# Will this change to a Trainium2 kernel pass its check?

The kernel runs 3 model parts in a row (pythia, phi, minicpm) on the 8 cores of one Trainium2 chip. It is written with Tile and Bass and kept as a source tree under src/, which a build step joins into one file. The check builds it, runs it in the instruction-level simulator with the race detector on, and compares the outputs with a reference. The source before the change passes.

## The change

~~~diff
--- a/src/common/exchange.py
+++ b/src/common/exchange.py
@@ -102,9 +102,9 @@
 def scatter_columns(exchange, name, recv, mine, arrive=True, after=None):
     exchange.broadcast(name, [(recv, mine)], after=after, rearrange="R p S n -> S p R n")
     return exchange.arrive(name, recv) if arrive else None
-def scatter_rows(exchange, name, recv, mine, each, after=None):
+def scatter_rows(exchange, name, recv, mine, each, after=None, arrive=True):
     exchange.broadcast(name, [(recv, mine)], after=after, rearrange="R (S i) f -> S (R i) f", sizes={"i": each})
-    return exchange.arrive(name, recv)
+    return exchange.arrive(name, recv) if arrive else None
 def gather_rows(exchange, name, recv, mine):
     exchange.broadcast(name, [(recv, mine)], repeat="R p f -> S (R p) f")
     return exchange.arrive(name, recv)
--- a/src/minicpm/mix.py
+++ b/src/minicpm/mix.py
@@ -52,8 +52,7 @@
     return [env.whole(name, 0)[:], env.whole(name, 1)[:, 0:P]]
 def run(env, beside, behind_mix, behind_x2):
     apply_w_uv(env)
-    send_mix(env)
-    behind_mix()
+    behind_mix(send_mix(env))
     load_tables(env, "silu")
     beside()
     clear_gate_slots(env)
--- a/src/phi/down.py
+++ b/src/phi/down.py
@@ -2,11 +2,10 @@
 from src.common.base import ALU, AX
 from src.common.evacuate import add, copy
 from src.common.partials import sum_cores
-from src.common.pipeline import copied
 from src.common.vectors import add_to_residual
 from src.common.weave import Woven
 from src.phi.attention import mix_values, transpose_p, turn_mix
-from src.phi.config import BEFORE, BEHIND, CHUNKS, CW, JT, LATE, N_CORES, NL, P, PARTS, REST, RUNS, SHARED, TOKS, TT, TW
+from src.phi.config import BEFORE, BEHIND, CHUNKS, CW, D, JT, LATE, N_CORES, NL, P, PARTS, REST, RUNS, SHARED, TOKS, TW
 from src.phi.exchanges import scatter_head, scatter_tokens, send_rows
 def part_of(c):
     return next((part, c - c0) for part, (c0, c1) in PARTS.items() if c0 <= c < c1)
@@ -34,6 +33,7 @@
     acc = [env.bank("sums0", [P, CW]) for _ in range(CHUNKS)]
     steps = [(j, c) for j in range(JT) for c in range(CHUNKS)]
     mlp = Woven([lambda j=j, c=c: hidden_products(env, acc[c][:], 0, c, j, j + 1, first=0) for j, c in steps]).run
+    prepare_residual(env, 0)
     mlp(8)
     transpose_p(env, 0)
     mlp(3)
@@ -42,23 +42,21 @@
     mix_values(env, 0)
     mlp(2)
     mix_values(env, 1)
-    prepare_residual(env)
-    env.rank(env.dve)
+    prepare_residual(env, 1)
     mlp(5)
     turn_mix(env, 0)
     mlp(4)
     turn_mix(env, 1)
     mlp()
-    partial = env.numbered("partial", 0)
     for c0, c1 in SHARED:
         rest_products(env, 0, [(acc[c][:], c) for c in range(c0, c1)], start=False)
         for c in range(c0, c1):
             mix_products(env, acc[c][:], 0, c, stop=True)
-            copy(env.dve if c % 2 else env.act, chunk(partial, c), acc[c][:])
-    add_residual(env, 0, env.dve)
-    scatter_head(env, partial)
-def chunk(tile, c):
-    return tile[:, c * CW : (c + 1) * CW]
+            take(env, 0, c, acc[c][:])
+    scatter_head(env, env.numbered("partial", 0))
+def take(env, tt, c, acc):
+    out = env.numbered("partial", tt)[:, c * CW : (c + 1) * CW]
+    return add(env.dve, out, acc, out)
 def second_tile(env, c0, c1, banks=None):
     tt, chunks, (part, _) = 1, range(c0, c1), part_of(c0)
     partial, banks = env.numbered("partial", 1), banks or [env.bank("sums1", [P, CW]) for _ in chunks]
@@ -69,13 +67,14 @@
                 rest_products(env, tt, [(bank[:], c) for bank, c in zip(banks, chunks)], start=True)
             mix_products(env, acc, tt, c)
             return hidden_products(env, acc, tt, c, 0, JT, last=JT - 1)
-        return copied(env, fill, acc, chunk(partial, c), [banks[n]])
+        return fill, lambda: [take(env, tt, c, acc)], [banks[n]]
     steps = [step(n) for n in range(len(chunks))]
     read = [env.hid, env.numbered("mixT", tt), *weights(env, part)]
-    env.pipeline.run(steps, len(steps), [env.act], [partial], name=f"phi_down_{c0}", read=read)
-def prepare_residual(env):
-    for tt in range(TT):
-        add_to_residual(env, env.total[tt][:], env.xres[:, tt, :], env.bsum[:])
+    env.pipeline.run(steps, len(steps), [env.dve], [partial], name=f"phi_down_{c0}", read=read)
+def prepare_residual(env, tt):
+    partial = env.numbered("partial", tt)
+    env.pool.memset(partial[:], 0.0)
+    add_to_residual(env, partial[:, bass.ds(env.rank(env.pool) * NL, NL)], env.xres[:, tt, :], env.bsum[:])
 def sum_head(env):
     sum_cores(env.dve, env.head[:], env.recvh[:], None, env.two[:], env.exchange.arrivals_only)
 def fold_matrices(env):
@@ -104,13 +103,11 @@
     second_tile(env, *BEFORE[1])
 def run_behind(env, bank, accs):
     second_tile(env, *BEHIND, [bank])
-    finish_tile(env, 0, accs, env.dve)
+    finish_tile(env, 0, accs, env.act)
 def run_late(env, bank):
     second_tile(env, *LATE, [bank])
-    add_residual(env, 1, env.pool)
-def add_residual(env, tt, engine):
-    own = env.numbered("partial", tt)[:, bass.ds(env.rank(engine) * NL, NL)]
-    add(engine, own, own, env.numbered("total", tt)[:])
-def send_second_tile(env):
-    scatter_tokens(env, 1)
+def send_second_tile(env, mixed):
+    scatter_tokens(env, 1, columns=slice(0, LATE[0] * CW), after=mixed, arrive=False)
+def send_last_chunk(env):
+    scatter_tokens(env, 1, columns=slice(LATE[0] * CW, D))
 
--- a/src/phi/exchanges.py
+++ b/src/phi/exchanges.py
@@ -1,6 +1,6 @@
 from src.common.exchange import scatter_columns, scatter_rows
 from src.common.handover import Rows
-from src.phi.config import FROM, N_CORES, P, RUNS, TOKS, TT
+from src.phi.config import D, FROM, N_CORES, P, RUNS, TOKS, TT
 NAMES = ("head", *(f"{what}{tt}" for what in ("sum", "out") for tt in range(TT)), "next")
 def buffers(env):
     env.rows = [Rows(env, f"rows{tt}", tt * P + first, P - first) for tt, first in enumerate(FROM)]
@@ -8,10 +8,10 @@
 def scatter_head(env, partial):
     mine = partial[0 : env.recvh.shape[0]].rearrange("p (r n) -> p r n", r=N_CORES)
     scatter_columns(env.exchange, "head", env.recvh[:], mine)
-def scatter_tokens(env, tt, after=None):
+def scatter_tokens(env, tt, columns=slice(0, D), after=None, arrive=True):
     rows = TOKS[tt] * N_CORES
-    recv, partial = env.recv[0:rows], env.numbered("partial", tt)[P - rows : P]
-    scatter_rows(env.exchange, f"sum{tt}", recv, partial, TOKS[tt], after=after)
+    recv, partial = env.recv[0:rows, columns], env.numbered("partial", tt)[P - rows : P, columns]
+    scatter_rows(env.exchange, f"sum{tt}", recv, partial, TOKS[tt], after=after, arrive=arrive)
 def send_rows(env, tt):
     rows, mine = env.rows[tt], env.numbered("mine", tt)
     parts = [mine[32 * g : 32 * g + TOKS[tt], :] for g in range(RUNS)]
--- a/src/phi/plan.py
+++ b/src/phi/plan.py
@@ -63,9 +63,7 @@
     hold(DOWN, SUMMED, mixT1=[P, 3, P]),
     hold(DOWN, DOWN, F32, inverse=[P, TT, HL]),
     hold(DOWN, TRAVEL, late=True, partial0=[P, D]),
-    hold(LAST, STORED, late=True, partial1=[P, D]),
-    hold(DOWN, DOWN, F32, total0=[P, NL]),
-    hold(DOWN, SUMMED, F32, late=True, total1=[P, NL]),
+    hold(DOWN, STORED, late=True, partial1=[P, D]),
     hold(LAST, TRAVEL, late=True, head=[HEAD, NL]),
     hold(LAST, LAST, F32, two=[HEAD, 2, NL]),
     hold(TRAVEL, SCORES, late=True, mine0=[P, TW]),
--- a/src/pythia/loads.py
+++ b/src/pythia/loads.py
@@ -6,7 +6,7 @@
     tile = env.numbered("x", i)
     return Load([tile], [(tile[:, a:b], env.ins["x"][i * P : (i + 1) * P, a:b]) for a, b in zip(edges, edges[1:])])
 def first_loads(env):
-    return [x_pieces(env, 0, (0, 1024, D)), x_pieces(env, 1, (0, SPLIT, D))]
+    return [x_pieces(env, 0, (0, 1536, D)), x_pieces(env, 1, (0, SPLIT, D))]
 def angles(env):
     tokens = lambda name: env.ins[name][:, :].rearrange("(i p) e -> p i e", p=P)
     return [Load([], [(env.angles[:, j], tokens(name)) for j, name in enumerate(("cos", "sin"))])]
--- a/src/schedule.py
+++ b/src/schedule.py
@@ -122,15 +122,19 @@
     stream.run("minicpm_gate_up_load4", gate_up([4]) + minicpm_loads.first_down_loads(three))
     minicpm_attention.run_context(three)
     enter("minicpm.mix")
+    def behind_mix(mixed):
+        stream.run("minicpm_mix_down_loads", minicpm_loads.mix_down_loads(three), exchange.mark())
+        phi_down.send_second_tile(two, mixed)
     def behind_x2():
-        phi_down.send_second_tile(two)
-        stream.run("minicpm_last_down_loads", minicpm_loads.last_down_loads(three), exchange.mark())
+        gate = exchange.mark()
+        phi_down.send_last_chunk(two)
+        stream.run("minicpm_last_down_loads", minicpm_loads.last_down_loads(three), gate)
         one.rows[2].store(one, ROW)
         two.rows[0].store(two, ROW)
     minicpm_mix.run(
         three,
         lambda: phi_down.run_late(two, three.ps[phi_plan.LATE_BANK]),
-        lambda: stream.run("minicpm_mix_down_loads", minicpm_loads.mix_down_loads(three), exchange.mark()),
+        behind_mix,
         behind_x2,
     )
     enter("minicpm.ffn")
~~~

## Review

The diff adds an arrive flag to scatter_rows and splits the sum1 exchange into two broadcasts. From the first hunk, in src/common/exchange.py: how do broadcast and mark count semaphores and order their sends?

~~~text
$ cat -n src/common/exchange.py | sed -n '1,80p'
1	from contextlib import ExitStack
2	from concourse import bass
3	from src.common.base import ENG, GROUPS, N_CORES
4	from src.common.order import no_wait, wait_for
5	from src.common.routes import seats
6	class Block:
7	    def __init__(self, names, buffers, sent=1, alternate=False):
8	        self.names, self.buffers, self.sent, self.alternate = list(names), list(buffers), sent, alternate
9	class Exchange:
10	    def __init__(self, tc):
11	        self.tc, self.nc, self.stack, self.cc, self.waiting = tc, tc.nc, ExitStack(), None, ()
12	    def open(self, block):
13	        self.close()
14	        names = block.names
15	        self.cc = self.stack.enter_context(self.tc.collective(
16	            replica_groups=GROUPS, shared_outs=block.buffers, sems=len(names) + block.sent,
17	            alternate_barrier_sems=block.alternate,
18	        ))
19	        sems = list(self.cc.sems)
20	        self.sents = sems[len(names) :]
21	        self.slots = dict(zip(names, sems))
22	        self.coming, self.rooted = dict.fromkeys(names, 0), dict.fromkeys(names, 0)
23	        self.triggers, self.waiting = [], set(names)
24	        self.forget_sent()
25	    def close(self):
26	        assert not self.waiting, f"nobody waits for {sorted(self.waiting)}"
27	        self.stack.close()
28	        self.cc = None
29	    def forget_sent(self):
30	        self.sources, self.broadcasts, self.pieces = [], 0, 0
31	    @property
32	    def sent(self):
33	        return self.sents[0] if self.sents else None
34	    def settle(self, seat=None, blocking=False):
35	        assert seat or not self.pieces
36	        count = self.broadcasts * self.nc.gpsimd.remote_dma_broadcast_local_sem_inc
37	        count += self.pieces * seat.engines(seat.rank, 0) if seat and seat.rank else 0
38	        self.cc.wait_inc(self.sent, count, acquire_for_writing=self.sources, block_collective=blocking)
39	    def next_sent(self):
40	        self.sents.pop(0)
41	        self.forget_sent()
42	    def broadcast(self, name, parts, sizes=None, after=None, **word):
43	        for dst, mine in parts:
44	            self.coming[name] += self.cc.remote_dma_broadcast_einops(
45	                dst, mine, remote_sem=self.slots[name], local_sem=self.sent, sizes=sizes, **word
46	            )
47	            if after is not None:
48	                wait_for(self.tc, self.cc.last_trigger.ins, after, "goes first")
49	            self.triggers.append(self.cc.last_trigger)
50	            self.sources.append(mine)
51	            self.broadcasts += 1
52	    def mark(self):
53	        return self.nc.gpsimd.nop()
54	    def send(self, name, seat, target, pairs):
55	        to, mask = seat.chip[target], seat.mask(seat.rank, target)
56	        for dst, mine in pairs:
57	            self.cc.remote_dma(
58	                dst, mine, remote_sem=self.slots[name], local_sem=self.sent, pid=to.pnc, routing_id=to.rid,
59	                dma_engine_mask=mask,
60	            )
61	    def settle_last(self):
62	        for seat in seats(self.tc, ENG.Pool):
63	            self.settle(seat, blocking=True)
64	    def to_root(self, routes):
65	        for name, pieces, _ in routes:
66	            self.rooted[name] += len(pieces(0))
67	            self.pieces += len(pieces(0))
68	            self.sources += [mine for _, mine in pieces(0)]
69	            self.waiting.remove(name)
70	        for seat in seats(self.tc, ENG.Pool):
71	            for name, pieces, buffer in routes:
72	                if seat.rank:
73	                    self.send(name, seat, 0, pieces(seat.rank))
74	                else:
75	                    engines = sum(seat.engines(r, 0) for r in range(1, N_CORES))
76	                    self.cc.wait_inc(self.slots[name], self.rooted[name] * engines, acquire=[buffer])
77	    def to_root_fused(self, name, pieces, buffer, inc):
78	        self.waiting.remove(name)
79	        for seat in seats(self.tc, ENG.Pool):
80	            if seat.rank == 0:
~~~

Lines 42-51 add each broadcast to coming[name], place after on the trigger, and append the source; arrive was not shown. What does arrive in lines 81-112 wait for and acquire, and does anything reset coming?

~~~text
$ cat -n src/common/exchange.py | sed -n '81,115p'
81	                self.cc.wait_inc(self.slots[name], inc, acquire=[buffer])
82	                continue
83	            to = seat.chip[0]
84	            there = lambda dst: bass.Dst(dst, rid=to.rid, pnc=to.pnc, write_sem=self.slots[name].sem)
85	            self.cc.remote_dma_fused([
86	                bass.RemoteDMATransfer(dma_engine_mask=mask, srcs=[bass.Src(mine)], dsts=[there(dst)])
87	                for dst, mine, mask in pieces(seat.rank)
88	            ])
89	    def swap(self, name, pieces, buffer):
90	        self.waiting.remove(name)
91	        for seat in seats(self.tc, ENG.Pool):
92	            mate = seat.rank ^ 1
93	            self.send(name, seat, mate, pieces(seat.rank))
94	            self.cc.wait_inc(self.slots[name], seat.engines(mate, seat.rank), acquire=[buffer])
95	    def arrive(self, name, *buffers):
96	        self.waiting.remove(name)
97	        return self.cc.wait_inc(self.slots[name], self.coming.pop(name), acquire=list(buffers))
98	    def arrivals_only(self, reader):
99	        return no_wait(self.tc, reader, self.triggers, "the arrivals cover the data")
100	    def store(self, queue, rank, out, src, row=None):
101	        queue.dma_start(out=out, in_=src, cond=rank == 0, max_dma_last_dim=row)
102	def scatter_columns(exchange, name, recv, mine, arrive=True, after=None):
103	    exchange.broadcast(name, [(recv, mine)], after=after, rearrange="R p S n -> S p R n")
104	    return exchange.arrive(name, recv) if arrive else None
105	def scatter_rows(exchange, name, recv, mine, each, after=None):
106	    exchange.broadcast(name, [(recv, mine)], after=after, rearrange="R (S i) f -> S (R i) f", sizes={"i": each})
107	    return exchange.arrive(name, recv)
108	def gather_rows(exchange, name, recv, mine):
109	    exchange.broadcast(name, [(recv, mine)], repeat="R p f -> S (R p) f")
110	    return exchange.arrive(name, recv)
111	def gather_columns(exchange, name, recv, mine, runs):
112	    by_core = recv.rearrange("p (c r f) -> p c r f", c=runs, r=N_CORES)
113	    exchange.broadcast(name, [(by_core, mine)], repeat="R p c f -> S p c R f")
114	    return exchange.arrive(name, recv)
~~~

Lines 95-97 show that arrive waits for the summed count, which it pops from coming, and acquires the buffers passed. Next comes src/phi/down.py, which the diff changes most. Who finishes sum1, which buffers does it read, and how do head, total and partial relate in lines 50-115?

~~~text
$ cat -n src/phi/down.py | sed -n '44,118p'
44	    mix_values(env, 1)
45	    prepare_residual(env)
46	    env.rank(env.dve)
47	    mlp(5)
48	    turn_mix(env, 0)
49	    mlp(4)
50	    turn_mix(env, 1)
51	    mlp()
52	    partial = env.numbered("partial", 0)
53	    for c0, c1 in SHARED:
54	        rest_products(env, 0, [(acc[c][:], c) for c in range(c0, c1)], start=False)
55	        for c in range(c0, c1):
56	            mix_products(env, acc[c][:], 0, c, stop=True)
57	            copy(env.dve if c % 2 else env.act, chunk(partial, c), acc[c][:])
58	    add_residual(env, 0, env.dve)
59	    scatter_head(env, partial)
60	def chunk(tile, c):
61	    return tile[:, c * CW : (c + 1) * CW]
62	def second_tile(env, c0, c1, banks=None):
63	    tt, chunks, (part, _) = 1, range(c0, c1), part_of(c0)
64	    partial, banks = env.numbered("partial", 1), banks or [env.bank("sums1", [P, CW]) for _ in chunks]
65	    def step(n):
66	        c, acc = chunks[n], banks[n][:]
67	        def fill():
68	            if n == 0:
69	                rest_products(env, tt, [(bank[:], c) for bank, c in zip(banks, chunks)], start=True)
70	            mix_products(env, acc, tt, c)
71	            return hidden_products(env, acc, tt, c, 0, JT, last=JT - 1)
72	        return copied(env, fill, acc, chunk(partial, c), [banks[n]])
73	    steps = [step(n) for n in range(len(chunks))]
74	    read = [env.hid, env.numbered("mixT", tt), *weights(env, part)]
75	    env.pipeline.run(steps, len(steps), [env.act], [partial], name=f"phi_down_{c0}", read=read)
76	def prepare_residual(env):
77	    for tt in range(TT):
78	        add_to_residual(env, env.total[tt][:], env.xres[:, tt, :], env.bsum[:])
79	def sum_head(env):
80	    sum_cores(env.dve, env.head[:], env.recvh[:], None, env.two[:], env.exchange.arrivals_only)
81	def fold_matrices(env):
82	    for tt, tok in enumerate(TOKS):
83	        select, rows = env.numbered("select", tt), tok * N_CORES
84	        env.dve.memset(select[:], 0.0)
85	        with env.nc.allow_low_precision("sums of one-hot rows are exact"):
86	            same = env.ident[0:rows, 0:rows].rearrange("p (r t) -> p t r", t=tok)
87	            env.dve.tensor_reduce(out=select[0:rows, 0:tok], in_=same, axis=AX.X, op=ALU.add)
88	def finish_tile(env, tt, accs, engine):
89	    rows, mine, at = TOKS[tt] * N_CORES, env.numbered("mine", tt), 0
90	    recv, select = env.recv[0:rows], env.numbered("select", tt)[0:rows]
91	    for acc in accs:
92	        end = at + acc.shape[1]
93	        for g in range(RUNS):
94	            part = recv[:, g * TW + at : g * TW + end]
95	            env.exchange.arrivals_only(env.mm(acc[32 * g : 32 * g + 32, :], select, part, start=True))
96	        copy(engine, mine[:, at:end], acc)
97	        at = end
98	    send_rows(env, tt)
99	def run_before(env, hand_over):
100	    second_tile(env, *BEFORE[0])
101	    sum_head(env)
102	    arrived = hand_over(env.head[:])
103	    scatter_tokens(env, 0, after=arrived)
104	    second_tile(env, *BEFORE[1])
105	def run_behind(env, bank, accs):
106	    second_tile(env, *BEHIND, [bank])
107	    finish_tile(env, 0, accs, env.dve)
108	def run_late(env, bank):
109	    second_tile(env, *LATE, [bank])
110	    add_residual(env, 1, env.pool)
111	def add_residual(env, tt, engine):
112	    own = env.numbered("partial", tt)[:, bass.ds(env.rank(engine) * NL, NL)]
113	    add(engine, own, own, env.numbered("total", tt)[:])
114	def send_second_tile(env):
115	    scatter_tokens(env, 1)
~~~

Line 97 of src/common/exchange.py makes arrive acquire the passed buffer alone, now the last columns, and finish_tile reads recv from column 0 (line 94) with triggers unwaited. Hazards: column cover of the wait, recv overwritten while tile 0 is read, partial and total placement, sent count, engine order. In what order does src/schedule.py place sends and reads?

~~~text
$ cat -n src/schedule.py | sed -n '78,157p'
78	    phi_up.run_norm(two)
79	    enter("phi.qk")
80	    exchange.settle_last()
81	    buffers = phi_exchanges.buffers(two) + minicpm_exchanges.buffers(three)
82	    exchange.open(Block(phi_exchanges.NAMES + minicpm_exchanges.NAMES, buffers, sent=0))
83	    stream.run("minicpm_first_loads", minicpm_loads.first_loads(three))
84	    phi_qkv.run_qk(two)
85	    enter("phi.v")
86	    stream.run("minicpm_early_loads", minicpm_loads.early_loads(three))
87	    phi_qkv.run_v(two)
88	    enter("phi.down")
89	    stream.run("minicpm_cache_loads", minicpm_loads.cache_loads(three))
90	    one.rows[3].store(one, ROW)
91	    stream.run("minicpm_w_uv", minicpm_loads.w_uv(three))
92	    minicpm_queries.first_constants(three)
93	    phi_down.first_tile(two)
94	    enter("phi.last")
95	    stream.run("minicpm_w_o0", minicpm_loads.w_o(three, 0), exchange.mark())
96	    minicpm_queries.ahead(three)
97	    phi_down.run_before(two, lambda rows: hand_to_minicpm(two, three, rows))
98	def hand_to_minicpm(two, three, rows):
99	    arrived = hand_over(two, "next", three.x[:], rows.unsqueeze(1), own=(two.pool, three.xs[:].unsqueeze(1)))
100	    three.stream.run("minicpm_w_o1", minicpm_loads.w_o(three, 1), two.exchange.mark())
101	    two.exchange.store(two.sp, two.rank(two.sp), two.out[0 : three.x.shape[0], :], three.x[:], row=ROW)
102	    return arrived
103	def store_last(two, after):
104	    two.stream.wait(after)
105	    two.rows[1].store(two)
106	def run_minicpm(program, one, two, three):
107	    enter, exchange, stream = program.arena.enter, program.exchange, program.stream
108	    enter("minicpm.queries")
109	    three.by_hand()
110	    gate_up = minicpm_loads.gate_up(three)
111	    stream.run("minicpm_gate_up_load0", gate_up([0]))
112	    scratch = two.recvh[:].rearrange("p r n -> p (r n)")
113	    travelling = minicpm_queries.run(three, scratch, lambda: phi_down.fold_matrices(two))
114	    enter("minicpm.travel")
115	    stream.run("minicpm_gate_up_load1", gate_up([1, 2]), travelling)
116	    phi_down.run_behind(two, three.ps[phi_plan.BEHIND_BANK], minicpm_mix.two_banks(three, "first_rows"))
117	    minicpm_keys.early_latents(three, 0)
118	    enter("minicpm.scores")
119	    stream.run("minicpm_gate_up_load3", gate_up([3]))
120	    minicpm_attention.run_scores(three)
121	    enter("minicpm.context")
122	    stream.run("minicpm_gate_up_load4", gate_up([4]) + minicpm_loads.first_down_loads(three))
123	    minicpm_attention.run_context(three)
124	    enter("minicpm.mix")
125	    def behind_x2():
126	        phi_down.send_second_tile(two)
127	        stream.run("minicpm_last_down_loads", minicpm_loads.last_down_loads(three), exchange.mark())
128	        one.rows[2].store(one, ROW)
129	        two.rows[0].store(two, ROW)
130	    minicpm_mix.run(
131	        three,
132	        lambda: phi_down.run_late(two, three.ps[phi_plan.LATE_BANK]),
133	        lambda: stream.run("minicpm_mix_down_loads", minicpm_loads.mix_down_loads(three), exchange.mark()),
134	        behind_x2,
135	    )
136	    enter("minicpm.ffn")
137	    last_rows = lambda: phi_down.finish_tile(two, 1, minicpm_mix.two_banks(three, "last_rows"), two.act)
138	    minicpm_ffn.run(three, last_rows, lambda left: store_last(two, left))
~~~

Line 97 of src/common/exchange.py passes the buffers as acquire, and the tile reads span columns beyond the last slice. How does the library turn acquire into an access?

~~~text
$ grep -rnE 'acquire|def wait_inc|last_trigger|no_wait|def remote_dma_broadcast_einops' lib/concourse
(library or docs, not printed)
~~~

src/schedule.py places finish_tile 0 at line 116, the sums of tile 1 in behind_x2 at 126, and finish_tile 1 inside minicpm_ffn.run at 137. The grep showed wait_inc in quad_alltoall.py 747-757. The diff passes send_mix's result on: which orders stand around both new sends?

~~~text
$ cat -n src/minicpm/mix.py | sed -n '1,80p'
1	from src.common.base import F32, P
2	from src.common.evacuate import copy, load_tables
3	from src.common.pe import warm_bank
4	from src.minicpm.config import B, CORES, HE, HL, NL, WARM
5	from src.minicpm.exchanges import send_mix, send_x2
6	from src.minicpm.ffn import clear_gate_slots, residual
7	def apply_w_uv(env):
8	    ctx = env.ctxt[:].rearrange("p c i m -> p c (i m)")
9	    mixed = [env.whole("mixed", i) for i in range(3)]
10	    parts = [(0, range(HL)), (1, range(3)), (1, range(3, HL))]
11	    for bank, (odd, heads) in zip(mixed, parts):
12	        for c in range(2):
13	            for h in heads:
14	                for j in range(4):
15	                    r = 2 * j + odd
16	                    m, col = CORES * h + r, HE * (h - heads[0])
17	                    out = bank[32 * j : 32 * j + 25, col : col + HE]
18	                    env.mm(out, ctx[:, c, m : m + 121 : 5], env.wuv[:, c, HL * r + h, :], start=h == heads[0] and c == 0)
19	    copy(env.act, env.mixrow[:, 0:NL], mixed[0][:, 0:NL])
20	    copy(env.act, env.mixrow[:, NL + 3 * HE :], mixed[2][:, 0 : 2 * HE])
21	    copy(env.dve, env.mixrow[:, NL : NL + 3 * HE], mixed[1][:, 0 : 3 * HE])
22	def transpose_mix(env):
23	    dst = env.mixt[:].bitcast(F32).rearrange("p c j (r i) -> p c j r i", r=CORES)
24	    for c in range(5):
25	        env.tr(env.whole16("mix_turned", c)[:, 0:P], env.mrecv[:, c::5], env.ident[:])
26	        src = env.whole("mix_turned", c)[:, 0:64].rearrange("p (r j i) -> p j r i", r=CORES, j=4)
27	        copy(env.act if c % 2 == 0 else env.dve, dst[:, c], src)
28	def _halves(env):
29	    return [(env.whole("w_o", half)[:, 0 : NL // 2], slice(NL // 2 * half, NL // 2 * half + NL // 2)) for half in range(2)]
30	def open_w_o(env):
31	    for acc, columns in _halves(env):
32	        env.mm(acc[0:B], env.ident[0:B, 0:B], env.xs[:, columns], start=True)
33	def apply_w_o(env):
34	    for c in range(5):
35	        for acc, columns in _halves(env):
36	            for j in range(4):
37	                rows, w = slice(32 * j, 32 * j + 32), env.wo[j // 2][:, j % 2, c, columns]
38	                env.mm(acc[rows], env.mixt[:, c, j, :], w, start=c == 0 and j > 0)
39	    for engine, (acc, columns) in zip((env.dve, env.act), _halves(env)):
40	        copy(engine, env.part[:, columns], acc)
41	def transpose_x2(env):
42	    group = lambda h: env.whole("x2_turned", h)[64 * h : 64 * h + B, 0 : 10 * B]
43	    out = [group(h).rearrange("p (t b) -> p t b", b=B) for h in range(2)]
44	    for n in range(10):
45	        for h in range(2):
46	            t = 2 * n + h
47	            cols = env.part[:, t::10] if t < 10 else env.part[:, t : t + 10 * (B - 1) + 1 - 10 : 10]
48	            env.mm(out[h][0 : cols.shape[1], n, :], cols, env.s4[:], start=n == 0)
49	    copy(env.dve, env.x2s[0:31, 0:10], out[0][0:31])
50	    copy(env.act, env.x2s[0:31, 10:20], out[1][0:31])
51	def two_banks(env, name):
52	    return [env.whole(name, 0)[:], env.whole(name, 1)[:, 0:P]]
53	def run(env, beside, behind_mix, behind_x2):
54	    apply_w_uv(env)
55	    send_mix(env)
56	    behind_mix()
57	    load_tables(env, "silu")
58	    beside()
59	    clear_gate_slots(env)
60	    warm_bank(env, *WARM["MIX"])
61	    open_w_o(env)
62	    transpose_mix(env)
63	    apply_w_o(env)
64	    transpose_x2(env)
65	    send_x2(env)
66	    behind_x2()
67	    residual(env)
68	    warm_bank(env, *WARM["X2"])
~~~

The library grep showed a synchronizes list made from acquire in quad_alltoall.py, not how a later reader of other columns is treated. Which lines of the docs say how such synchronized regions order readers?

~~~text
$ grep -rnE 'synchronizes|overlapping (region|access|byte)|acquire=' docs
(library or docs, not printed)
~~~

mix.py 55-66 puts behind_mix after send_mix and behind_x2 after send_x2, run_late between. The docs grep pointed to 02-tile.md 86-87 and 154. The slice-only acquire weighs most: how do no_wait and the phi configuration read?

~~~text
$ grep -rnE 'last_rows|def (no_wait|wait_for|send_mix|send_x2|residual|copied|add_to_residual|numbered|rank|whole)\b|declare_no_dep|declare_dep|^(P, |D|CW|TW|RUNS|TOKS|LATE|BEHIND|BEFORE|SHARED|PARTS|CHUNKS|REST)\b|total[01]?\b|forget_sent|next_sent|\.settle' src
src/pythia/sums.py:34:    env.exchange.settle()
src/pythia/sums.py:35:    env.exchange.next_sent()
src/pythia/down.py:61:            sums.settle(env)
src/pythia/config.py:4:D = 2560
src/pythia/config.py:18:REST = FQ - 2 * P
src/pythia/config.py:27:PARTS = 2
src/schedule.py:80:    exchange.settle_last()
src/schedule.py:137:    last_rows = lambda: phi_down.finish_tile(two, 1, minicpm_mix.two_banks(three, "last_rows"), two.act)
src/schedule.py:138:    minicpm_ffn.run(three, last_rows, lambda left: store_last(two, left))
src/common/norm.py:17:def row_squares(env, total, row, junk):
src/common/norm.py:18:    env.act.activation(junk, row, ACT.Square, accum_out=total)
src/common/packer.py:109:        bundle.settle(offset)
src/common/order.py:2:def wait_for(tc, inst, after, reason):
src/common/order.py:5:def no_wait(tc, inst, others, reason):
src/common/order.py:7:        tc.declare_no_dep(inst.ins, other.ins, reason=reason)
src/common/vectors.py:28:def add_to_residual(env, out, x, biases):
src/common/exchange.py:24:        self.forget_sent()
src/common/exchange.py:29:    def forget_sent(self):
src/common/exchange.py:39:    def next_sent(self):
src/common/exchange.py:41:        self.forget_sent()
src/common/exchange.py:63:            self.settle(seat, blocking=True)
src/common/program.py:34:    def numbered(self, name, i):
src/common/program.py:43:    def whole(self, name, i=0):
src/common/program.py:51:    def rank(self, engine):
src/common/softmax.py:18:def exponentials(env, out, scores, factor, bias, total=None):
src/common/softmax.py:19:    more = {} if total is None else {"accum_out": total}
src/common/softmax.py:21:def divide_sums(env, out, sums, total, inverse):
src/common/softmax.py:22:    env.dve.reciprocal(inverse, total)
src/common/softmax.py:24:def inverse_total(env, inverse, total, sums):
src/common/softmax.py:25:    env.dve.tensor_reduce(total, sums, AX.X, ALU.add)
src/common/softmax.py:26:    env.dve.reciprocal(inverse, total)
src/common/pipeline.py:2:def copied(env, fill, acc, out, tiles):
src/phi/down.py:78:        add_to_residual(env, env.total[tt][:], env.xres[:, tt, :], env.bsum[:])
src/phi/down.py:113:    add(engine, own, own, env.numbered("total", tt)[:])
src/phi/config.py:4:D = 2560
src/phi/config.py:20:CHUNKS = 5
src/phi/config.py:21:CW = D // CHUNKS
src/phi/config.py:22:PARTS = {"a": (0, 3), "b": (3, 4), "c": (4, 5)}
src/phi/config.py:23:REST = NL - 2 * P
src/phi/config.py:28:SHARED = ((0, 2), (2, 4), (4, 5))
(57 lines in all)
~~~

order.py 5-7 shows no_wait declaring no dependency on each trigger; config gives D 2560 and CW 512. The place of last_rows was not shown, nor LATE and RUNS. Which PE work stands in the ffn that schedule.py 138 runs?

~~~text
$ cat -n src/minicpm/ffn.py | sed -n '1,80p'
1	from src.common.base import ACT, ALU, AX, F32, P
2	from src.common.evacuate import copy
3	from src.common.partials import add_up
4	from src.common.pe import warm_bank
5	from src.common.norm import inverse_root
6	from src.minicpm.config import B, CORES, D, EPS, KT_D, KT_F, NB, NL, REM, WARM, WD_CHUNKS, WG_CHUNKS
7	from src.minicpm.exchanges import send_out, send_partial, store
8	GROUPS_F = ((0, 192), (192, 192), (384, 192), (576, 224))
9	def _gate_up_bank(env, rows=slice(0, P)):
10	    return env.whole("gate_up")[rows, 0:448].rearrange("p (j n) -> p j n", j=2)
11	def clear_gate_slots(env):
12	    env.dve.memset(_gate_up_bank(env, slice(0, 96))[:, :, 192:224], 0.0)
13	def _x2t(env, half):
14	    return env.x2t[:, 10 * half : 10 * half + 10]
15	def square_x2(env):
16	    for half in range(2):
17	        env.act.activation(env.sq2[:, 10 * half : 10 * half + 10], _x2t(env, half), ACT.Square)
18	def apply_g_m(env):
19	    for odd, lo, hi in ((0, 0, 2), (0, 2, 5), (1, 0, 5), (0, 5, 10), (1, 5, 10)):
20	        tiles = slice(2 * lo + odd, 2 * hi, 2)
21	        gain = env.gmt[:, tiles].unsqueeze(2).to_broadcast([P, hi - lo, B])
22	        env.dve.tensor_tensor(env.h2t[:, tiles, :], _x2t(env, odd)[:, lo:hi, :], gain, ALU.mult)
23	def sum_of_squares(env):
24	    with env.nc.allow_low_precision("sum of squares, averaged over 2560 features"):
25	        env.dve.tensor_reduce(env.sqs[:], env.sq2[:].rearrange("p t b -> p b t"), AX.X, ALU.add)
26	def rms_of_x2(env):
27	    acc = env.whole("squares")[:, 0:1]
28	    for g in range(4):
29	        env.mm(acc[32 * g : 32 * g + 32, :], env.sqs[:], env.ones[:, 0:1], start=True)
30	    inverse_root(env, env.r2[:], acc, D, EPS, env.mhalf)
31	def gate_up(env, tiles):
32	    for t in tiles:
33	        weights, at = env.cut("wg", WG_CHUNKS, t)
34	        for g, (a, w) in enumerate(GROUPS_F):
35	            out = _gate_up_bank(env, slice(32 * g, 32 * g + 32))
36	            env.mm(out[:, :, 0:w], env.h2t[:, t, :], weights[:, :, at, a : a + w], start=t == 0)
37	def gated_activation(env):
38	    gu = _gate_up_bank(env)
39	    env.act.activation(env.gz[:], gu[:, 0, :], ACT.Silu, scale=env.r2[:])
40	    env.dve.scalar_tensor_tensor(env.hid[:], gu[:, 1, :], env.r2[:], env.gz[:], ALU.mult, ALU.mult)
41	def hid_transposes(env):
42	    turned = [env.whole16("hid_turned", g) for g in range(4)]
43	    rows = [slice(32 * g, 32 * g + 32) for g in range(4)]
44	    rest = turned[3][0:REM, KT_F * B : KT_F * B + B]
45	    env.tr(rest, env.hid[rows[3], 192:224], env.ident[rows[3], rows[3]])
46	    for t in range(KT_F):
47	        for g in range(4):
48	            src = env.hid[rows[g], t : 192 : KT_F]
49	            env.tr(turned[g][rows[g], B * t : B * t + B], src, env.ident[rows[g], rows[g]])
50	    for g in range(4):
51	        dst = env.hidt[rows[g]].rearrange("p t b -> p (t b)")
52	        copy(env.dve if g % 2 == 0 else env.act, dst.bitcast(F32), turned[g][rows[g], 0 : KT_F * B].bitcast(F32))
53	    copy(env.act, env.hidr[:].bitcast(F32), rest.bitcast(F32))
54	def residual(env):
55	    for g in range(4):
56	        out = env.whole("out")[32 * g : 32 * g + 32, 0:NB]
57	        env.mm(out, env.s4[:], env.part[:, NB * g : NB * g + NB], start=True)
58	def down(env):
59	    parts = tuple((env.whole("shares", i), *which) for i, which in enumerate(((0, 4), (4, 2), (6, 2))))
60	    def tile_(hid, w, parts, first_core=0, start=False):
61	        w = w.rearrange("p (s n) -> p s n", n=NL)
62	        for bank, s, n in parts:
63	            s -= first_core
64	            for g in range(4):
65	                out = bank[32 * g : 32 * g + 32, 0 : n * NB]
66	                env.mm(out, hid, w[:, s : s + n, NB * g : NB * g + NB], start=start)
67	    tile_(env.hidr[:], env.wdr[:], parts, start=True)
68	    for t in range(KT_F - 1):
69	        w, at = env.cut("wd", WD_CHUNKS, t)
70	        tile_(env.hidt[:, t, :], w[:, at, :], parts)
71	    last = env.hidt[:, KT_F - 1, :]
72	    tile_(last, env.wdl[0][:], parts[:1])
73	    tile_(last, env.wdl[1][:], parts[1:], first_core=4)
74	    for engine, (bank, s, n) in zip((env.dve, env.act, env.dve), parts):
75	        copy(engine, env.psend[:, s : s + n].rearrange("p s n -> p (s n)"), bank[:, 0 : n * NB])
76	def sum_shares(env):
77	    out = env.whole("out")[:, 0:NB]
78	    add_up(env, out, [env.precv[:, r, :] for r in range(CORES)])
79	    copy(env.dve, env.fin[:], out)
80	def run(env, last_rows, stores):
~~~

The configuration lines of the last grep did not show LATE, BEFORE, BEHIND, TW, TOKS or RUNS. What are their values, so that the columns that the one wait covers can be compared with the first columns read by finish_tile?

~~~text
$ cat -n src/phi/config.py | sed -n '1,40p'
1	from src.common.base import ALL_CORES, N_CORES, P
2	T = 256
3	TT = T // P
4	D = 2560
5	KC = 4
6	KD = D // P
7	KS = KD // KC
8	DC = P * KC
9	DOWNS = (4, 6, 10)
10	UP_CUTS = (*((k, k + 1) for k in range(4)), *((k, k + 2) for k in range(4, KD, 2)))
11	FIRST_CUTS = 5
12	MID_CUT, NORM_CUT = 7, 9
13	HEADS = 32
14	HL = HEADS // N_CORES
15	E = 80
16	ROT = 16
17	NL = HL * E
18	FL = 10240 // N_CORES
19	JT = FL // P
20	CHUNKS = 5
21	CW = D // CHUNKS
22	PARTS = {"a": (0, 3), "b": (3, 4), "c": (4, 5)}
23	REST = NL - 2 * P
24	ROWS = ("b_q", "b_k", "b_v", "b_o", "b_down")
25	SCALE = 0.111803399
26	EPS = 1e-5
27	MASKED = -1e30
28	SHARED = ((0, 2), (2, 4), (4, 5))
29	BEFORE = (0, 2), (2, 3)
30	BEHIND, LATE = (3, 4), (4, 5)
31	HEAD = 32
32	FROM = (HEAD, 0)
33	TOKS = tuple((P - first) // N_CORES for first in FROM)
34	RUNS = 4
35	TW = D // RUNS
36	def input_shard_spec():
37	    by_column, by_entry = (None, ALL_CORES), (ALL_CORES,)
38	    return {
39	        "w_q": by_column, "b_q": by_entry,
40	        "w_k": by_column, "b_k": by_entry,
~~~

The docs grep pointed to 02-tile.md lines 86, 87 and 154 on waits that list tiles, other cores' writes, and overlap. Does Tile order a reader after a wait that names other bytes of the same tensor?

~~~text
$ cat -n docs/trainium-docs/programming-models/02-tile.md | sed -n '78,156p'
(library or docs, not printed)
~~~

TW is 640, LATE is chunk 4, thus columns 2048 to 2559; ffn.py's printed lines show last_rows as a parameter of run, but not its call. Does run, from line 80, place it after PE work that needs a gpsimd wait later than the sum1 wait?

~~~text
$ cat -n src/minicpm/ffn.py | sed -n '80,115p'
80	def run(env, last_rows, stores):
81	    square_x2(env)
82	    apply_g_m(env)
83	    sum_of_squares(env)
84	    gate_up(env, (*range(0, 10, 2), *range(1, 10, 2)))
85	    rms_of_x2(env)
86	    gate_up(env, (*range(10, KT_D, 2), *range(11, KT_D, 2)))
87	    gated_activation(env)
88	    last_rows()
89	    warm_bank(env, *WARM["ACTIVATION"])
90	    hid_transposes(env)
91	    warm_bank(env, *WARM["THIN2"])
92	    down(env)
93	    send_partial(env)
94	    stores(warm_bank(env, *WARM["SHARES_LEAVE"]))
95	    warm_bank(env, *WARM["SHARES"])
96	    sum_shares(env)
97	    send_out(env)
98	    store(env)
~~~

ffn.py puts last_rows at line 88, ahead of send_partial at 93, so the lines show no later gpsimd wait that PE must meet first. The one arrival wait names columns 2048 to 2559, yet the first reads begin at column 0. Does the check report those reads as a race?

## Verdict

1. The change sends sum1 as two broadcasts, columns 0 to 2047 behind the mix and 2048 to 2559 behind x2 (LATE = (4, 5), CW = 512). Residuals move into partial before the products.
2. Count: exchange.py 44 adds both broadcasts to coming, and line 97 waits for the total. Closed.
3. Overwriting recv: finish_tile 0 reads it at schedule.py 116, before attention and the mix. The early send follows send_mix's result, likely the mix arrival, which peers' later PE products feed. Likely closed; send_mix was not read.
4. Reading recv: before, scatter_rows acquired all columns in arrive. Now arrive, called with the second broadcast, acquires columns 2048 to 2559 alone. finish_tile 1 reads g * 640 + at onwards, 0 to 511 for g = 0, outside the acquired slice. arrivals_only (98-99) also removes the order on the triggers. ffn.py 88 runs these reads before send_partial (93); the x2 work ahead needs the x2 arrival, which stands before the sum1 wait. Nothing read orders them after the arrivals. This weighs most and fires, if Tile orders by overlapping bytes.
5. Open: placement of partial0 and partial1 from DOWN, the removed total tiles, the gpsimd rank register, the Pythia load split, and the sent semaphore at settle. They weigh less.

Forecast: data race.

## The check

~~~text
tile_stack_pythia_phi_minicpm.py: 50 modules, 2892 lines
E   concourse.bass_interp.WorkerRaceCondition: Worker process crashed during simulation: 1 (exit code 1), 2 (exit code 1), 3 (exit code 1), 4 (exit code 1), 5 (exit code 1), 6 (exit code 1), 7 (exit code 1), 8 (exit code 1)
E   Worker 1 raised bass_rust.RaceCondition: Multi-core race on phi_recv_6648: prior op issued by core 0, current op issued by core 0 (detected on core 0)
E   READ(phi_recv_6648) without proper synchronization with prior op WRITE(phi_recv_6648) that updates collective_3_88 to 18, but this READ only waited on collective_3_88 >= 16.
E   Prior Instruction I-8503 :  PL RemoteDMABroadcastHostgenTriggerAnt wait:S[DMAHOSTGEN1_88]>=64 out=[dt.bfloat16@phi_recv_6648_set:[[2560, 128], [1, 2048]]] in=[dt.bfloat16@phi_partial1_7008_set:[[2560, 128], [1, 2048]]] contiguous_bytes=4096 remote_sem=116 remote_sem_name=collective_3_88 local_sem_update=SyncUpdate(sync_type='semaphore', id=147, ant_name='DMAHOSTGEN2_88', update_mode='sem-add-imm', update_value=16, update_reg=None) src_stride_d=4194304 src_stride_i=262144 src_stride_j=0 dst_stride_s=4194304 dst_stride_i=262144 dst_stride_j=0 dim_i=16 dim_j=1 dst_shared=False cce=0 cce_dtype=0 replica_group_size=8 port_peer_only=False  layer=timed_kernel
E   Current Instruction I-8747 :  PE Matmult out=[dt.float32@minicpm_bank2_7204_set:[[512, 32], [1, 512]]] in=[dt.bfloat16@phi_recv_6648_set:[[2560, 128], [1, 512]], dt.bfloat16@phi_select1_7352_set:[[32, 128], [1, 32]]] start_tensor_calc=True stop_tensor_calc=True tile_size=(128, 32) tile_position=(0, 0) ldweights=False  layer=timed_kernel
E   Prior WRITE AP: PhysicalAccessPattern(ap=[[2560, 16], [1, 2048]], offset=0, dtype=dt.bfloat16, dynamic_ap_info=None, memref='phi_recv_6648', memsetref='phi_recv_6648_set', shape_register=None, bass_ap=None)
E   Current READ AP: PhysicalAccessPattern(ap=[[2560, 128], [1, 512]], offset=0, dtype=dt.bfloat16, dynamic_ap_info=None, memref='phi_recv_6648', memsetref='phi_recv_6648_set', shape_register=None, bass_ap=None)
E   Shadow view of prior WRITE:3647
E   Shadow view of current READ:3953
E   Prior Instruction Traceback:
E     File "test_sim_stack_pythia_phi_minicpm.py", line 1161, in test_tile_stack_pythia_phi_minicpm
E       _rtest()
E     File "test_sim_stack_pythia_phi_minicpm.py", line 867, in test_tile_stack_pythia_phi_minicpm
E       _ret = tile_stack_pythia_phi_minicpm_kernel(tc, ins, outs)
E     File "src/main.py:9, in tile_stack_pythia_phi_minicpm_kernel
E       schedule__run(tc, ins, outs)
E     File "src/schedule.py:38, in schedule__run
E       schedule__run_minicpm(program, one, two, three)
E     File "src/schedule.py:134, in schedule__run_minicpm
E       minicpm_mix__run(
E     File "src/minicpm/mix.py:55, in minicpm_mix__run
E       behind_mix(minicpm_exchanges__send_mix(env))
E     File "src/schedule.py:127, in behind_mix
E       phi_down__send_second_tile(two, mixed)
E     File "src/phi/down.py:110, in phi_down__send_second_tile
E       phi_exchanges__scatter_tokens(env, 1, columns=slice(0, phi_config__LATE[0] * phi_config__CW), after=mixed, arrive=False)
E     File "src/phi/exchanges.py:14, in phi_exchanges__scatter_tokens
E       common_exchange__scatter_rows(env.exchange, f"sum{tt}", recv, partial, phi_config__TOKS[tt], after=after, arrive=arrive)
E     File "src/common/exchange.py:106, in common_exchange__scatter_rows
E       exchange.broadcast(name, [(recv, mine)], after=after, rearrange="R (S i) f -> S (R i) f", sizes={"i": each})
E     File "src/common/exchange.py:44, in broadcast
E       self.coming[name] += self.cc.remote_dma_broadcast_einops(
E     File "concourse/tile.py", line 989, in remote_dma_broadcast_einops
E     File "concourse/bass.py", line 830, in remote_dma_broadcast_einops
E   Current Instruction Traceback:
E     File "test_sim_stack_pythia_phi_minicpm.py", line 1161, in test_tile_stack_pythia_phi_minicpm
E       _rtest()
E     File "test_sim_stack_pythia_phi_minicpm.py", line 867, in test_tile_stack_pythia_phi_minicpm
...
E     File "src/common/program.py:54, in mm
E       return self.pe.matmul(out, lhsT=lhsT, rhs=rhs, start=start, stop=True, skip_group_check=True)
E   caused by RuntimeError: in instruction I-8747: OpDebugInfo(OpDebugInfoData { op_name: None, tensorizer_id: None, filename: Some("tile_stack_pythia_phi_minicpm.py"), lineno: Some(712), bass_funcname: Some("common_program__Layer.mm"), kernel_name: Some("test_tile_stack_pythia_phi_minicpm:timed_kernel"), 
E   (The other workers' errors are in this exception's `raised`, and on stderr.)
1 failed
~~~

## Finding the cause

The check reports a READ of phi_recv_6648 by the PE matmul I-8747, columns 0 to 511, against the WRITE by trigger I-8503 of columns 0 to 2047, which confirms the uncovered columns. Does an arrival wait that names the whole rows of recv after the second broadcast let the check pass?

The message names the write of the first sum1 broadcast (I-8503, 2048 columns of phi_recv, sent from behind_mix at src/schedule.py:127) and the matmul I-8747, which reads 512 columns from offset 0. Its semaphore is written to 18, yet the read has waited for 16 at most. In the changed src/phi/exchanges.py, scatter_tokens cuts recv to the columns sent, and scatter_rows hands that cut to exchange.arrive. No arrive call goes with the first broadcast; the one with the second acquires columns 2048 to 2559. The count from src/common/exchange.py:97 covers both broadcasts, but the early columns are not in acquire. arrivals_only (src/common/exchange.py:98-99) removes the order on the triggers, so the matmul has no wait for those columns.

~~~diff
--- a/src/phi/exchanges.py
+++ b/src/phi/exchanges.py
@@ -11,7 +11,9 @@
 def scatter_tokens(env, tt, columns=slice(0, D), after=None, arrive=True):
     rows = TOKS[tt] * N_CORES
     recv, partial = env.recv[0:rows, columns], env.numbered("partial", tt)[P - rows : P, columns]
-    scatter_rows(env.exchange, f"sum{tt}", recv, partial, TOKS[tt], after=after, arrive=arrive)
+    scatter_rows(env.exchange, f"sum{tt}", recv, partial, TOKS[tt], after=after, arrive=False)
+    if arrive:
+        env.exchange.arrive(f"sum{tt}", env.recv[0:rows])
 def send_rows(env, tt):
     rows, mine = env.rows[tt], env.numbered("mine", tt)
     parts = [mine[32 * g : 32 * g + TOKS[tt], :] for g in range(RUNS)]
~~~

The wait now acquires all 2560 columns after both broadcasts, so the tile 1 matmuls should wait for the full count and the reported race should go. Both sends keep their places. The check likely passes; the placement of the partial tiles and the order of the early send against peers' reads were not fully read.

~~~text
tile_stack_pythia_phi_minicpm.py: 50 modules, 2894 lines
Relative error of output 0 in the simulator: 4.098e-03
Relative error of output 1 in the simulator: 6.195e-03
Relative error of output 2 in the simulator: 7.914e-03
1 passed
~~~

## Why

The change sends sum1 in two broadcasts and cuts recv in scatter_tokens (src/phi/exchanges.py) to the columns sent. arrive runs with the second alone: its count covers both broadcasts, but its acquire names columns 2048 to 2559. arrivals_only declares no dependency on the triggers. The check raised RaceCondition on phi_recv_6648: matmul I-8747 read 512 columns from offset 0, which trigger I-8503 writes, having waited for collective_3_88 >= 16 where the write brings it to 18. The patch changed the arrival wait alone, to acquire all columns of the rows of recv, and the check passed.

In these runs, an arrival wait that counted both broadcasts but acquired the second one's columns left the matmul racing, while the source before and the patched version, whose wait acquired every column sent, passed.

Read before the verdict: src/common/exchange.py:1-80, src/common/exchange.py:81-115, src/phi/down.py:44-118, src/schedule.py:78-157, src/minicpm/mix.py:1-80, src/minicpm/ffn.py:1-80, src/phi/config.py:1-40, docs/trainium-docs/programming-models/02-tile.md:78-156, src/minicpm/ffn.py:80-115.
